# Will this change to a Trainium2 kernel pass its check?

The kernel runs 3 model parts in a row (bitnet, griffin, tinyllama) on the 8 cores of one Trainium2 chip. It is written with Tile and Bass and kept as a source tree under src/, which a build step joins into one file. The check builds it, runs it in the instruction-level simulator with the race detector on, and compares the outputs with a reference. The source before the change passes.

## The change

~~~diff
--- a/src/common/consts.py
+++ b/src/common/consts.py
@@ -8,6 +8,7 @@
         Item("ident", (P, P), BF, 0, last),
         Item("ident32", (P, P), F32, 0, last),
         Item("swap", (P, P), BF, 0, B_ATTN),
+        Item("mk", (1, 256), F32, 0, last),
         Item("ones", (P, 512), BF, 0, last),
         Item("ones32", (P, P), F32, 0, last),
         Item("tri", (P, P), BF, 0, last),
--- a/src/common/exchange.py
+++ b/src/common/exchange.py
@@ -1,8 +1,8 @@
 from src.common.arena import Item
 from src.common.dims import BF, CORES, F32, GROUPS, P
 from src.common.stages import LAST, LOAD
-SENDS = 40
-BUFFERS = {"ex_a": (P, 9216, BF), "ex_b": (P, 9216, BF), "ex_t": (48, 2560, BF), "ex_p0": (CORES, 320, F32), "ex_p1": (CORES, 512, F32)}
+SENDS = 48
+BUFFERS = {"ex_a": (P, 9216, BF), "ex_b": (P, 9216, BF), "ex_t": (48, 2560, BF), "ex_p0": (CORES, 320, F32), "ex_p1": (CORES, 512, F32), "ex_mk": (CORES, 256, F32)}
 ITEMS = [Item(n, (p, c), t, LOAD, LAST) for n, (p, c, t) in BUFFERS.items()]
 class Exchange:
     def __init__(self, tc, stack, arena):
--- a/src/schedule.py
+++ b/src/schedule.py
@@ -29,6 +29,10 @@
     stream.run("b_wqx", "b_wq", "b_rope", "b_wo", "b_wox", "b_wgu0", "b_wgu1", "b_xown", "b_xownb", "b_xext")
     load.gains(k)
     attend.masks(k)
+def mark(k, i, src):
+    m = k.ar.sb("mk")[:, 32 * i : 32 * i + 32]
+    k.nc.gpsimd.tensor_copy(m, src)
+    k.ex.stack(k.ar.sb("ex_mk")[:, 32 * i : 32 * i + 32], m)
 def later_columns(k):
     g_load.columns(k)
     t_load.columns(k)
@@ -53,6 +57,12 @@
         if i:
             heads[i - 1][2]()
         qkv.pick(k, i)
+    for i, n in enumerate(("b_wq", "b_wo", "b_wox", "b_wgu0", "b_wgu1")):
+        w = k.ar.sb(n)
+        mark(k, i, w[:1, w.shape[1] - 1, :32])
+    d = k.nc.dram_tensor("mkd", [8, 256], k.f32)
+    for i in range(5):
+        k.nc.sync.dma_start(out=d[:, 32 * i : 32 * i + 32], in_=k.ar.sb("ex_mk")[:, 32 * i : 32 * i + 32])
     for g in range(2):
         qkv.turn_keys(k, g)
     heads[2][2]()
~~~

## Review

The change adds five cross-core sends of weight corners and five reads of ex_mk. How does src/schedule.py order the mark block against the weight loads and the head steps?

~~~text
$ cat -n src/schedule.py | sed -n '1,80p'
1	from src.bitnet import attend, down, load, norm_in, out, qkv, up
2	from src.common import consts
3	from src.common.dims import ACT
4	from src.common.weave import Weave
5	from src.griffin import down as g_down
6	from src.griffin import enter, gates, proj, rates
7	from src.griffin import load as g_load
8	from src.griffin import out as g_out
9	from src.griffin import up as g_up
10	from src.tinyllama import attend as t_attend
11	from src.tinyllama import cache, tables
12	from src.tinyllama import enter as t_enter
13	from src.tinyllama import load as t_load
14	from src.tinyllama import out as t_out
15	from src.tinyllama import qkv as t_qkv
16	def start(k):
17	    nc, stream = k.nc, k.stream
18	    load.gains_in(k)
19	    nc.scalar.preload_act_table(ACT.Exp)
20	    k.read_index(nc.vector)
21	    consts.make(nc, k.ar)
22	    load.clear(k)
23	    stream.run(*(f"b_x{b}_{i}" for i in range(2) for b in range(3)), "b_wkv")
24	    k.read_index(nc.sync, nc.gpsimd)
25	    consts.warm(nc, k.ar, "warm7", 9)
26	    norm_in.gains(k)
27	    consts.warm(nc, k.ar, "warm7", 5)
28	    stream.fine = True
29	    stream.run("b_wqx", "b_wq", "b_rope", "b_wo", "b_wox", "b_wgu0", "b_wgu1", "b_xown", "b_xownb", "b_xext")
30	    load.gains(k)
31	    attend.masks(k)
32	def later_columns(k):
33	    g_load.columns(k)
34	    t_load.columns(k)
35	    k.cols.load("rows", "rows")
36	def tables_of_all(k):
37	    rates.columns(k)
38	    proj.zero_pad(k)
39	    proj.tap_matrices(k)
40	    tables.rotation(k)
41	    tables.masks(k)
42	    tables.zero_queries(k)
43	def first_projections(k):
44	    for g in range(3):
45	        qkv.kv(k, g)
46	    k.read_index(k.nc.scalar)
47	    norm_in.turn_rope(k)
48	    norm_in.rope_tables(k)
49	    heads = [qkv.queries(k, j) for j in (2, 0, 1)]
50	    for i, (sums, products, _) in enumerate(heads):
51	        sums()
52	        products()
53	        if i:
54	            heads[i - 1][2]()
55	        qkv.pick(k, i)
56	    for g in range(2):
57	        qkv.turn_keys(k, g)
58	    heads[2][2]()
59	def bitnet(k):
60	    def first_norm():
61	        out.rstd_sum(k, 0)
62	        up.pack_tails(k, 1)
63	    def first_spread():
64	        out.rstd_spread(k, 0)
65	        up.pack_tails(k, 2)
66	    start(k)
67	    norm_in.stats(k)
68	    norm_in.turn_x(k)
69	    norm_in.rstd(k)
70	    first_projections(k)
71	    attend.run(k, {1: lambda: None, 2: lambda: qkv.turn_keys(k, 2)})
72	    norm_in.residual(k)
73	    k.cols.turn("rows1", "b_s")
74	    k.nc.gpsimd.memset(k.ar.sb("b_wgut")[:], 0.0)
75	    out.run(k)
76	    k.stream.run("b_wgu2", after="mix")
77	    k.stream.run("b_wd", "b_wdt", "b_wdx", "b_wdtx")
78	    later_columns(k)
79	    up.pack_tails(k, 0)
80	    up.by_chunk(k, 0, {1: lambda: out.squares(k, 2), 7: first_norm, 13: first_spread})
~~~

The block stands between the head steps and qkv.turn_keys, before attend.run; the weights are streamed in start. How does src/common/exchange.py implement stack, semaphores, and the SENDS limit?

~~~text
$ cat -n src/common/exchange.py | sed -n '1,80p'
1	from src.common.arena import Item
2	from src.common.dims import BF, CORES, F32, GROUPS, P
3	from src.common.stages import LAST, LOAD
4	SENDS = 40
5	BUFFERS = {"ex_a": (P, 9216, BF), "ex_b": (P, 9216, BF), "ex_t": (48, 2560, BF), "ex_p0": (CORES, 320, F32), "ex_p1": (CORES, 512, F32)}
6	ITEMS = [Item(n, (p, c), t, LOAD, LAST) for n, (p, c, t) in BUFFERS.items()]
7	class Exchange:
8	    def __init__(self, tc, stack, arena):
9	        self.tc, self.scope, self.ar = tc, stack, arena
10	        self.bufs = [arena.sb(n)[:] for n in BUFFERS]
11	    def claim(self, buf):
12	        self.bufs.append(buf)
13	    def open(self):
14	        self.cc = self.scope.enter_context(self.tc.collective(replica_groups=GROUPS, shared_outs=self.bufs, sems=SENDS))
15	        self.free = list(self.cc.sems)
16	    def view(self, name, width, at=0, rows=None):
17	        buf = self.ar.sb(name)
18	        n = buf.shape[0] if rows is None else rows
19	        return buf[:n, at : at + CORES * width].rearrange("p (r f) -> p r f", r=CORES)
20	    def _send(self, every, mine, **pattern):
21	        sem = self.free.pop(0)
22	        inc = self.cc.remote_dma_broadcast_einops(every, mine, remote_sem=sem, **pattern)
23	        sent = self.cc.last_trigger
24	        self.cc.wait_inc(sem, inc, acquire=[every])
25	        return sent
26	    def gather(self, every, mine):
27	        return self._send(every, mine, repeat="R p f -> S p R f")
28	    def scatter(self, every, mine):
29	        return self._send(every, mine, rearrange="R p S f -> S p R f")
30	    def stack(self, every, mine):
31	        return self._send(every, mine, repeat="R p f -> S (R p) f")
~~~

Each send pops its own semaphore, and wait_inc acquires the whole destination slice, so receive counts are per send. Hazards to decide: placement of mk and ex_mk, the number of sends against SENDS, queue order, and reads of weight corners. How does src/common/stream.py gate, order and publish a load, and which bytes of the tile does it declare?

~~~text
$ cat -n src/common/stream.py | sed -n '1,80p'
1	from src.common.dims import row_bytes
2	from src.common.order import wait_for
3	RING = {"big": 10, "small": 1, "rows": 2}
4	LIMIT, MANY = 256 * 1024, 4
5	def cut(out, in_):
6	    if len(out.shape) < 3:
7	        return [(out, in_)]
8	    n, step = out.shape[1], out.shape[0] * row_bytes((1, *out.shape[2:]), out.dtype)
9	    if step > LIMIT and len(out.shape) == 3:
10	        width = out.shape[2] * LIMIT // step
11	        spans = [slice(a, min(a + width, out.shape[2])) for a in range(0, out.shape[2], width)]
12	        return [(out[:, i : i + 1, at], in_[:, i : i + 1, at]) for i in range(n) for at in spans]
13	    many = max(1, min(LIMIT // step, MANY))
14	    return [(out[:, a : min(a + many, n)], in_[:, a : min(a + many, n)]) for a in range(0, n, many)]
15	class Stream:
16	    def __init__(self, k, loads):
17	        self.k, self.loads, self.fine = k, loads, False
18	        self.sems = {q: [k.tc.alloc_semaphore(f"{q}{i}", fresh=True) for i in range(n)] for q, n in RING.items()}
19	        self.turn = dict.fromkeys(RING, 0)
20	    def run(self, *items, after=None, queue="big"):
21	        for item in items:
22	            self._load(item, after, queue)
23	            after = None
24	    def _load(self, item, after, queue):
25	        tc, tile = self.k.tc, self.k.ar.sb(item)
26	        pieces = self.loads[item](self.k, tile)
27	        if self.fine:
28	            pieces = [piece for pair in pieces for piece in cut(*pair)]
29	        section = self.issue(tile, pieces, queue)
30	        if after is not None:
31	            wait_for(tc, section, self.k.marks[after], "the exchange goes first")
32	    def issue(self, tile, pieces, queue):
33	        tc = self.k.tc
34	        engine = tc.nc.scalar if queue == "small" else tc.nc.sync
35	        sem = self.sems[queue][self.turn[queue] % RING[queue]]
36	        self.turn[queue] += 1
37	        with tc.tile_critical(done={(sem, 16 * len(pieces)): [tile[:]]}) as section:
38	            for out, in_ in pieces:
39	                engine.dma_start(out=out, in_=in_).then_inc(sem, 16)
40	        return section
~~~

Lines 33 to 39 of src/common/stream.py showed one critical section per weight on sync, publishing the whole tile on a ring of ten semaphores that later loads reuse. How does src/common/arena.py place mk and ex_mk, and does it reorder others?

~~~text
$ cat -n src/common/arena.py | sed -n '1,80p'
1	from dataclasses import dataclass
2	from src.common.dims import row_bytes
3	SBUF_BYTES = 206 * 1024
4	BANK_BYTES = 2048
5	BANKS = 8
6	ALIGN = 64
7	@dataclass(frozen=True)
8	class Item:
9	    name: str
10	    shape: tuple
11	    dtype: object
12	    first: int
13	    last: int
14	    copies: int = 1
15	    def one(self):
16	        return -(-row_bytes(self.shape, self.dtype) // ALIGN) * ALIGN
17	    def bytes(self):
18	        return self.one() * self.copies
19	def pack(items):
20	    placed, offsets = [], {}
21	    for it in sorted(items, key=lambda i: (-i.bytes(), i.first, i.name)):
22	        live = sorted((o, o + n) for o, n, a, b in placed if a <= it.last and it.first <= b)
23	        at = 0
24	        for lo, hi in live:
25	            if lo - at >= it.bytes():
26	                break
27	            at = max(at, hi)
28	        assert at + it.bytes() <= SBUF_BYTES, f"arena: no room for {it.name} at {at}, {it.bytes()} bytes"
29	        assert it.name not in offsets, f"arena: {it.name} is listed twice"
30	        offsets[it.name] = at
31	        placed.append((at, it.bytes(), it.first, it.last))
32	    return offsets
33	class Arena:
34	    def __init__(self, tc, stack, items, banks):
35	        self.items = {it.name: it for it in items}
36	        self.offsets = pack(items)
37	        self.pool = stack.enter_context(tc.sbuf_pool(name="arena", bufs=1))
38	        self.banks = stack.enter_context(tc.psum_pool(name="banks", bufs=1))
39	        self.plan = banks
40	        self.tiles, self.turn, self.made = {}, {}, 0
41	    def _tile(self, it, copy):
42	        self.made += 1
43	        tag = f"{it.name}_{self.made}"
44	        return self.pool.tile(list(it.shape), it.dtype, name=tag, tag=tag, offset=self.offsets[it.name] + copy * it.one())
45	    def sb(self, name):
46	        if name not in self.tiles:
47	            self.tiles[name] = self._tile(self.items[name], 0)
48	        return self.tiles[name]
49	    def next(self, name):
50	        it = self.items[name]
51	        n = self.turn.get(name, 0)
52	        self.turn[name] = n + 1
53	        return self._tile(it, n % it.copies)
54	    def bank(self, name, i, shape, dtype):
55	        k = self.plan[name][i % len(self.plan[name])]
56	        assert k * BANK_BYTES + row_bytes(shape, dtype) <= BANKS * BANK_BYTES, shape
57	        self.made += 1
58	        tag = f"bank{k}_{self.made}"
59	        return self.banks.tile(list(shape), dtype, name=tag, tag=tag, offset=k * BANK_BYTES)
~~~

Which lines declare the five weight tiles with their shapes and lives, which lines load them, and which lines read or write them?

~~~text
$ grep -rnE 'b_wq\b|b_wo\b|b_wox|b_wgu|b_wqx|f32\b|dram_tensor' src
src/griffin/down.py:11:        ps = ar.bank(f"g_down{h}", n, (P, 4, TH), k.f32)
src/griffin/down.py:22:        ps = ar.bank("g_sum", 2 * h + j, (P, TH), k.f32)
src/griffin/proj.py:13:        ps = k.ar.bank(banks, first + i, (P, TH), k.f32)
src/griffin/proj.py:40:    ps = ar.bank("g_conv", h, (P, 2, TH), k.f32)
src/schedule.py:29:    stream.run("b_wqx", "b_wq", "b_rope", "b_wo", "b_wox", "b_wgu0", "b_wgu1", "b_xown", "b_xownb", "b_xext")
src/schedule.py:74:    k.nc.gpsimd.memset(k.ar.sb("b_wgut")[:], 0.0)
src/schedule.py:76:    k.stream.run("b_wgu2", after="mix")
src/common/rank0.py:14:        self.rows = k.nc.dram_tensor(name, list(shape), BF)
src/common/kit.py:17:        self.f32, self.cores = F32, {}
src/tinyllama/attend.py:8:    s = ar.bank("t_s", rb, (P, KEYS), k.f32)
src/tinyllama/attend.py:35:    ps = ar.bank("t_mix", rb, (P, 4, E), k.f32)
src/tinyllama/qkv.py:8:    q, new, v = ar.bank("t_qkv", 0, (P, 4, NB), k.f32), ar.bank("t_qkv", 2, (P, NB), k.f32), ar.bank("t_qkv", 3, (NB, E), k.f32)
src/tinyllama/qkv.py:23:    turned = ar.bank("t_qkv", 1, (P, 2, 4, PAIRS), k.f32)
src/tinyllama/qkv.py:37:    turned = ar.bank("t_qkv", 2, (P, NB), k.f32)
src/tinyllama/out.py:14:        ps = ar.bank("t_out", j, (P, B), k.f32)
src/bitnet/down.py:23:        ps = ar.bank("b_down2" if g == 2 else "b_down", j, (P, n if j < 2 else n // 2), k.f32)
src/bitnet/norm_in.py:35:    ps = [ar.bank("b_x", i, (P, T), k.f32) for i in range(4)]
src/bitnet/norm_in.py:51:    rows = ar.bank("b_stat", 0, (P, T), k.f32)
src/bitnet/plan.py:25:    Item("b_wq", (P, CHUNKS, 256), BF, LOAD, B_Q),
src/bitnet/plan.py:26:    Item("b_wqx", (P, CHUNKS, P), BF, LOAD, B_ATTN),
src/bitnet/plan.py:27:    Item("b_wo", (P, CHUNKS, 256), BF, LOAD, B_OUT),
src/bitnet/plan.py:28:    Item("b_wox", (P, CHUNKS, P), BF, LOAD, B_OUT),
src/bitnet/plan.py:29:    Item("b_wgu0", (P, 8, 2 * FF_OWN), BF, LOAD, G_PROJ),
src/bitnet/plan.py:30:    Item("b_wgu1", (P, 8, 2 * FF_OWN), BF, LOAD, G_PROJ),
src/bitnet/plan.py:31:    Item("b_wgu2", (P, 4, 2 * FF_OWN), BF, LOAD, G_PROJ),
src/bitnet/plan.py:32:    Item("b_wgut", (P, CHUNKS, P), BF, B_ATTN, G_PROJ),
src/bitnet/up.py:16:    t = k.ar.sb(f"b_wgu{c % 2}")[:, c // 2] if c < 16 else k.ar.sb("b_wgu2")[:, c - 16]
src/bitnet/up.py:21:        src = k.ar.sb(f"b_wgu{part}")[:, :, i * FF_OWN + FF_BLOCKS * P : (i + 1) * FF_OWN]
src/bitnet/up.py:22:        k.nc.vector.tensor_copy(k.ar.sb("b_wgut")[:, chunks, 64 * i : 64 * i + FF_TAIL], src)
src/bitnet/up.py:27:        ps = held[j] = [ar.bank("b_up2" if early else "b_up", 2 * j + i, (P, n), k.f32) for i in range(2)]
src/bitnet/up.py:44:    ps = [[k.ar.bank("b_up", 2 * j + i, (P, size(g)), k.f32) for i in range(2)] for j in range(FF_BLOCKS)]
src/bitnet/up.py:58:    ps, out = k.ar.bank("b_tail", 0, (P, size(g)), k.f32), k.ar.sb(f"b_hidt{g}")
src/bitnet/up.py:59:    accumulate(k.nc, ps[:], [(k.ar.sb("b_wgut")[:, c, :], a) for c, a in moving(x2_landing(k, g), g)])
src/bitnet/attend.py:26:        self.s = ar.bank("b_s", self.n, (P, T), k.f32)
src/bitnet/attend.py:52:        mix = k.ar.bank("b_mix", 0, (P, P), k.f32)
src/bitnet/load.py:50:    "b_wq": first("bitnet_w_q", own), "b_wqx": first("bitnet_w_q", extra),
src/bitnet/load.py:53:    "b_wo": square("bitnet_w_o", own), "b_wox": square("bitnet_w_o", extra),
src/bitnet/load.py:54:    "b_wgu0": up(0), "b_wgu1": up(1), "b_wgu2": up(2),
src/bitnet/qkv.py:8:    ps, own = ar.bank("b_kv", g, (P, 2, KV_OWN), k.f32), ar.sb("b_kvrow")[:n, g]
src/bitnet/qkv.py:37:    ps = ar.bank("b_q", j, (P, T), k.f32)
(45 lines in all)
~~~

Line 21 of src/common/arena.py packs largest first, so two items live to the end with 1024 bytes each may move smaller items or run out at line 28. Line 17 of src/common/kit.py provides k.f32. Which bitnet tiles, b_wq among them, are listed with which lives?

~~~text
$ cat -n src/bitnet/plan.py | sed -n '1,80p'
1	from src.bitnet.config import CHUNKS, D, FF_BLOCKS, FF_OWN, FF_TAIL, HALF_T, KV_OWN, OWN, PIECES, RUN, T, TOKENS
2	from src.common.arena import Item
3	from src.common.dims import BF, CORES, F32, P
4	from src.common.stages import B_ATTN, B_DOWN, B_IN, B_KV, B_OUT, B_Q, B_UP, G_OUT, G_PROJ, LOAD, T_OUT
5	ITEMS = [
6	    *(Item(f"b_x{b}_{i}", (m, s.stop - s.start), BF, LOAD, B_IN) for b, (_, m) in enumerate(TOKENS) for i, s in enumerate(PIECES)),
7	    Item("b_junk", (P, 3, D), BF, B_IN, B_IN),
8	    Item("b_wkv", (P, 2, CHUNKS, KV_OWN), BF, LOAD, B_KV),
9	    Item("b_ga", (CHUNKS // RUN, RUN * P), BF, LOAD, B_IN),
10	    Item("b_ga32", (P, CHUNKS), F32, LOAD, B_IN),
11	    Item("b_kvrow", (P, 3, 2, KV_OWN), BF, B_KV, B_Q),
12	    Item("b_kvall", (P, 3, 2, 640), BF, B_Q, B_Q),
13	    Item("b_kv", (P, 3, 2, 2, P), BF, B_Q, B_ATTN),
14	    Item("b_xown", (P, 2, 256), BF, LOAD, B_ATTN),
15	    Item("b_xownb", (64, 256), BF, LOAD, B_ATTN),
16	    Item("b_xext", (64, 3, P), BF, LOAD, B_ATTN),
17	    Item("b_xT", (P, CHUNKS, T), BF, B_IN, B_ATTN),
18	    Item("b_xres", (P, OWN), F32, B_IN, B_OUT),
19	    Item("b_stat", (P, 16), F32, LOAD, B_DOWN),
20	    Item("b_rope", (P, 2, 3, 64), BF, LOAD, B_Q),
21	    Item("b_rstd", (P, T), F32, B_IN, B_Q),
22	    Item("b_cosq", (P, T), F32, B_IN, B_ATTN),
23	    Item("b_sinq", (P, T), F32, B_IN, B_ATTN),
24	    Item("b_turn", (P, T), BF, B_Q, B_ATTN, 6),
25	    Item("b_wq", (P, CHUNKS, 256), BF, LOAD, B_Q),
26	    Item("b_wqx", (P, CHUNKS, P), BF, LOAD, B_ATTN),
27	    Item("b_wo", (P, CHUNKS, 256), BF, LOAD, B_OUT),
28	    Item("b_wox", (P, CHUNKS, P), BF, LOAD, B_OUT),
29	    Item("b_wgu0", (P, 8, 2 * FF_OWN), BF, LOAD, G_PROJ),
30	    Item("b_wgu1", (P, 8, 2 * FF_OWN), BF, LOAD, G_PROJ),
31	    Item("b_wgu2", (P, 4, 2 * FF_OWN), BF, LOAD, G_PROJ),
32	    Item("b_wgut", (P, CHUNKS, P), BF, B_ATTN, G_PROJ),
33	    Item("b_wd", (P, CORES, FF_BLOCKS, 256), BF, B_Q, G_OUT),
34	    Item("b_wdx", (P, CORES, FF_BLOCKS, P), BF, B_OUT, G_OUT),
35	    Item("b_wdt", (FF_TAIL, CORES, 256), BF, B_Q, G_OUT),
36	    Item("b_wdtx", (FF_TAIL, CORES, P), BF, B_OUT, G_OUT),
37	    Item("b_krot", (P, 3, 2, P), BF, B_Q, B_Q),
38	    Item("b_ktmp", (P, 3, 4, 2, 64), BF, B_Q, B_Q),
39	    Item("b_kT", (P, 2, T), BF, B_Q, B_ATTN),
40	    Item("b_qT", (P, 2, T), BF, B_Q, B_ATTN),
41	    Item("b_qx", (P, HALF_T), BF, B_Q, B_ATTN),
42	    Item("b_masks", (64, 2, 192), BF, LOAD, B_IN),
43	    Item("b_maskx", (64, 192), BF, LOAD, B_ATTN),
44	    Item("b_p", (P, T), BF, B_ATTN, B_ATTN, 6),
45	    Item("b_pT", (P, 3, P), BF, B_ATTN, B_ATTN, 3),
46	    Item("b_soft", (P, 4), F32, B_ATTN, B_ATTN, 6),
47	    Item("b_mix", (P, OWN), BF, B_ATTN, B_OUT),
48	    Item("b_mixh", (P, CHUNKS, HALF_T), BF, B_OUT, B_OUT),
49	    *(Item(f"b_hidh{g}", (P, FF_BLOCKS, CORES, n // 2), BF, B_DOWN, G_OUT if g == 2 else B_DOWN) for g, (_, n) in enumerate(TOKENS)),
50	    *(Item(f"b_hidth{g}", (FF_TAIL, CORES, n // 2), BF, B_DOWN, G_OUT if g == 2 else B_DOWN) for g, (_, n) in enumerate(TOKENS)),
51	    Item("b_x2", (P, OWN), F32, B_OUT, G_OUT),
52	    Item("b_x2g", (P, OWN), BF, B_OUT, B_UP),
53	    Item("b_sq", (P, OWN), BF, B_OUT, B_UP),
54	    Item("b_part", (1, T), F32, B_OUT, B_UP),
55	    *(Item(f"b_rstd2_{g}", (P, n), F32, B_UP, G_PROJ if g == 2 else B_UP) for g, (_, n) in enumerate(TOKENS)),
56	    Item("b_act", (P, 3, P), F32, B_UP, G_PROJ, 3),
57	    *(Item(f"b_hid{g}", (P, FF_BLOCKS * n), BF, B_UP, G_OUT if g == 2 else B_DOWN) for g, (_, n) in enumerate(TOKENS)),
58	    *(Item(f"b_hidt{g}", (FF_TAIL, n), BF, B_UP, G_OUT if g == 2 else B_DOWN) for g, (_, n) in enumerate(TOKENS)),
59	    Item("b_y", (P, OWN), BF, B_UP, G_OUT),
60	    Item("b_yrow", (P, 3, 256), BF, B_DOWN, T_OUT),
61	    Item("b_yrowx", (64, 3, P), BF, B_DOWN, T_OUT),
62	]
63	BANKS = {
64	    "b_x": (0, 1, 2, 3), "b_stat": (4,), "b_tables": (5, 6), "b_kv": (7, 0, 1), "b_q": (2, 3, 7),
65	    "b_s": (0, 1), "b_turn": (2, 3), "b_mix": (4,),
66	    "b_out": (6, 7, 5), "b_up": (0, 1, 2, 3, 6, 7), "b_tail": (5,), "b_down": (6, 7, 4),
67	    "b_up2": (0, 1, 6, 7, 2, 3), "b_down2": (0, 7, 4), "b_rows": (4, 5),
68	}
~~~

In which numerical order do the stages LOAD, B_Q, B_ATTN, B_OUT, G_PROJ and LAST stand?

~~~text
$ cat -n src/common/stages.py | sed -n '1,60p'
1	LOAD, B_IN, B_KV, B_Q, B_ATTN, B_OUT, B_UP, B_DOWN, G_PROJ, G_GATE, G_OUT, G_UP, G_DOWN, T_QKV, T_ATTN, T_OUT = range(16)
2	LAST = T_OUT
~~~

Do the loads in src/bitnet/load.py fill the last chunk and its first 32 columns in partition 0 of each of the five weight tiles?

~~~text
$ cat -n src/bitnet/load.py | sed -n '1,80p'
1	from concourse import bass
2	from src.bitnet.config import CHUNKS, FF_BLOCKS, FF_OWN, HALF_T, KV_OWN, PIECES, RUN, T
3	from src.common.dims import CORES, P, blocks
4	def chunks(w, cols):
5	    return w[:, cols].rearrange("(k p) n -> p k n", p=P)
6	def in_runs(w, cols):
7	    return w.rearrange("(a p b) n -> p a b n", p=P, b=RUN)[:, :, :, cols]
8	def by_run(t):
9	    return t.rearrange("p (a b) n -> p a b n", b=RUN)
10	def own(k):
11	    return bass.ds(k.core(k.nc.sync).id * 256, 256)
12	def extra(k):
13	    return bass.ds(k.core(k.nc.sync).quad * P + 2048, P)
14	def x_rows(b, piece):
15	    a, m = blocks(T)[b]
16	    return lambda k, t: [(t[:], k.ins["bitnet_x"][a : a + m, PIECES[piece]])]
17	def rope(k, t):
18	    pieces = []
19	    for i, name in enumerate(("bitnet_cos", "bitnet_sin")):
20	        pieces += [(t[:, i, :2, :], k.ins[name][:256].rearrange("(b p) n -> p b n", p=P)), (t[:64, i, 2, :], k.ins[name][256:T])]
21	    return pieces
22	def x_extra(k, t):
23	    x, half, m = k.ins["bitnet_x"][:, extra(k)], k.core(k.nc.sync).half, HALF_T // 5
24	    both = x[:256].rearrange("(g p) n -> p g n", g=2)[bass.ds(half * 2 * m, 2 * m)]
25	    return [(t[:, :2, :], both), (t[:m, 2, :], x[256:T][bass.ds(half * m, m)])]
26	def square(name, cols):
27	    return lambda k, t: [(t[:], chunks(k.ins[name], cols(k)))]
28	def first(name, cols):
29	    return lambda k, t: [(by_run(t[:])[:, a], in_runs(k.ins[name], cols(k))[:, a]) for a in range(CHUNKS // RUN)]
30	def up(part):
31	    def pieces(k, t):
32	        out = []
33	        for i, name in enumerate(("bitnet_w_gate", "bitnet_w_up")):
34	            w = k.ins[name]
35	            rows = w[:2048].rearrange("(r j p) n -> j p r n", j=2, p=P)[part] if part < 2 else chunks(w[2048:], slice(0, FF_OWN))
36	            out.append((t[:, :, i * FF_OWN : (i + 1) * FF_OWN], rows))
37	        return out
38	    return pieces
39	def down(cols, tail):
40	    def pieces(k, t):
41	        w = k.ins["bitnet_w_down"].rearrange("(r f) n -> r f n", f=FF_OWN)
42	        if tail:
43	            return [(t[:], w[:, FF_BLOCKS * P :, :].rearrange("r p n -> p r n")[:, :, cols(k)])]
44	        body = w[:, : FF_BLOCKS * P, :].rearrange("r (j p) n -> p r j n", p=P)
45	        return [(t[:, r], body[:, r, :, cols(k)]) for r in range(CORES)]
46	    return pieces
47	LOADS = {
48	    **{f"b_x{b}_{i}": x_rows(b, i) for b in range(3) for i in range(2)}, "b_rope": rope,
49	    "b_wkv": lambda k, t: [(by_run(t[:, s]), in_runs(k.ins[f"bitnet_w_{n}"], slice(0, KV_OWN))) for s, n in enumerate("kv")],
50	    "b_wq": first("bitnet_w_q", own), "b_wqx": first("bitnet_w_q", extra),
51	    "b_xown": lambda k, t: [(t[:], k.ins["bitnet_x"][:256, own(k)].rearrange("(b p) n -> p b n", p=P))],
52	    "b_xownb": lambda k, t: [(t[:], k.ins["bitnet_x"][256:T, own(k)])], "b_xext": x_extra,
53	    "b_wo": square("bitnet_w_o", own), "b_wox": square("bitnet_w_o", extra),
54	    "b_wgu0": up(0), "b_wgu1": up(1), "b_wgu2": up(2),
55	    "b_wd": down(own, False), "b_wdt": down(own, True), "b_wdx": down(extra, False), "b_wdtx": down(extra, True),
56	}
57	def gains_in(k):
58	    t = k.ar.sb("b_ga")
59	    k.stream.issue(t, [(t[:], k.ins["bitnet_g_a"].rearrange("(a n) -> a n", n=RUN * P))], "small")
60	def gains(k):
61	    gm, core = k.ins["bitnet_g_m"].rearrange("(k p) -> k p", p=P), k.core(k.nc.sync)
62	    k.cols.add("b_gm", gm[bass.ds(core.id * 2, 2), :])
63	    k.cols.add("b_gm", gm[bass.ds(core.quad + 16, 1), :])
64	    k.cols.load("rows1", "rows")
65	def clear(k):
66	    nc, ar = k.nc, k.ar
67	    nc.gpsimd.memset(ar.sb("b_rope")[64:, :, 2, :], 0.0)
~~~

Each of the five weight tiles is filled whole by lines 26 to 38 of src/bitnet/load.py, so the corners are defined. Memory fit and semaphore supply stay open. Which lines in src/griffin build every Item with its shape, type and life, so the packing of lines 19 to 32 of src/common/arena.py can be worked through?

~~~text
$ grep -rnE 'Item\(|ITEMS|items\(' src/griffin
src/griffin/plan.py:5:ITEMS = [
src/griffin/plan.py:6:    Item("g_wu", (P, CHUNKS, 256), BF, B_UP, G_PROJ),
src/griffin/plan.py:7:    Item("g_wy", (P, CHUNKS, 256), BF, B_UP, G_PROJ),
src/griffin/plan.py:8:    Item("g_wr", (P, CHUNKS, 256), BF, B_UP, G_GATE),
src/griffin/plan.py:9:    Item("g_wi", (P, CHUNKS, 256), BF, B_UP, G_GATE),
src/griffin/plan.py:10:    Item("g_wo", (P, CHUNKS, 256), BF, B_UP, G_OUT),
src/griffin/plan.py:11:    Item("g_wg", (P, CHUNKS, FF_OWN), BF, G_GATE, G_UP),
src/griffin/plan.py:12:    Item("g_wm", (P, CHUNKS, FF_OWN), BF, B_DOWN, G_UP),
src/griffin/plan.py:13:    Item("g_wd", (P, FF_BLOCKS, D), BF, G_OUT, G_DOWN),
src/griffin/plan.py:14:    Item("g_col", (P, 32), F32, B_UP, G_DOWN),
src/griffin/plan.py:15:    Item("g_xg", (P, OWN), BF, B_UP, G_PROJ),
src/griffin/plan.py:16:    Item("g_sq", (P, OWN), BF, B_UP, G_OUT),
src/griffin/plan.py:17:    Item("g_part", (1, 2 * T), F32, B_UP, G_UP),
src/griffin/plan.py:18:    Item("g_rstd", (P, T), F32, G_PROJ, G_PROJ),
src/griffin/plan.py:19:    Item("g_rstd0", (P, TH), F32, G_UP, G_UP),
src/griffin/plan.py:20:    Item("g_rstd1", (P, TH), F32, G_UP, G_UP),
src/griffin/plan.py:21:    Item("g_diag", (P, TAPS, 2, P), BF, B_UP, G_PROJ),
src/griffin/plan.py:22:    Item("g_pad", (P, 2, T + TAPS - 1), BF, B_UP, G_PROJ),
src/griffin/plan.py:23:    Item("g_tmp", (P, TH), F32, G_PROJ, G_UP, 8),
src/griffin/plan.py:24:    Item("g_side", (P, 2, T), F32, G_PROJ, G_GATE),
src/griffin/plan.py:25:    Item("g_u", (P, 2, T), F32, G_PROJ, G_GATE),
src/griffin/plan.py:26:    Item("g_ub", (P, OWN), BF, G_PROJ, G_GATE),
src/griffin/plan.py:27:    Item("g_gate", (P, 6, TH), F32, G_GATE, G_GATE, 4),
src/griffin/plan.py:28:    Item("g_trail", (P, 2, T), F32, G_GATE, G_GATE),
src/griffin/plan.py:29:    Item("g_mix", (P, OWN), BF, G_GATE, G_OUT),
src/griffin/plan.py:30:    Item("g_x2", (P, OWN), F32, G_OUT, G_DOWN),
src/griffin/plan.py:31:    Item("g_x2g", (P, OWN), BF, G_OUT, G_UP),
src/griffin/plan.py:32:    Item("g_part0", (P, CORES, OWN_H), BF, G_UP, G_DOWN),
src/griffin/plan.py:33:    Item("g_part1", (P, CORES, OWN_H), BF, G_UP, G_DOWN),
src/griffin/plan.py:34:    Item("g_hid0", (P, FF_BLOCKS * TH), BF, G_UP, G_DOWN),
src/griffin/plan.py:35:    Item("g_hid1", (P, FF_BLOCKS * TH), BF, G_UP, G_DOWN),
src/griffin/plan.py:36:    Item("g_y", (P, OWN), BF, G_DOWN, T_OUT),
src/griffin/plan.py:37:    Item("g_yrow", (P, 2, 256), BF, G_DOWN, T_OUT),
src/griffin/load.py:7:LOADS = {f"g_{item}": weight(f"griffin_w_{name}") for item, name in WEIGHTS.items()}
~~~

Which items does the tinyllama part list, with which lives and sizes?

~~~text
$ grep -rnE 'Item\(|ITEMS|items\(' src/tinyllama
src/tinyllama/plan.py:5:ITEMS = [
src/tinyllama/plan.py:6:    Item("t_k", (P, NB, SC * E), BF, G_UP, G_DOWN),
src/tinyllama/plan.py:7:    Item("t_kT", (P, PAIRS, S), BF, G_DOWN, T_ATTN),
src/tinyllama/plan.py:8:    Item("t_v", (P, NB, SC * E), BF, G_UP, T_ATTN),
src/tinyllama/plan.py:9:    Item("t_wq", (P, CHUNKS, G * E), BF, G_UP, T_QKV),
src/tinyllama/plan.py:10:    Item("t_wk", (P, CHUNKS, 2 * E), BF, G_UP, T_QKV),
src/tinyllama/plan.py:11:    Item("t_wk1", (P, CHUNKS, E), BF, G_UP, T_QKV),
src/tinyllama/plan.py:12:    Item("t_wv", (P, CHUNKS, E), BF, G_UP, T_QKV),
src/tinyllama/plan.py:13:    Item("t_rot", (P, 2, E), BF, B_UP, T_QKV),
src/tinyllama/plan.py:14:    Item("t_rot32", (P, 3, 2, E), F32, B_UP, B_UP),
src/tinyllama/plan.py:15:    Item("t_maskn", (P, 2, NB), BF, B_UP, T_ATTN),
src/tinyllama/plan.py:16:    Item("t_mask4", (P, 4), F32, B_UP, T_ATTN),
src/tinyllama/plan.py:17:    Item("t_mask16", (P, 16), F32, B_UP, B_UP),
src/tinyllama/plan.py:18:    Item("t_xg", (P, 2, B), BF, G_DOWN, T_QKV),
src/tinyllama/plan.py:19:    Item("t_sq", (P, 2 * B), BF, G_DOWN, T_QKV),
src/tinyllama/plan.py:20:    Item("t_part", (1, B), F32, G_DOWN, T_QKV),
src/tinyllama/plan.py:21:    Item("t_mine", (CORES, NB), F32, T_QKV, T_QKV),
src/tinyllama/plan.py:22:    Item("t_x", (P, CHUNKS, NB), BF, T_QKV, T_QKV),
src/tinyllama/plan.py:23:    Item("t_stat", (P, 8), F32, T_QKV, T_ATTN),
src/tinyllama/plan.py:24:    Item("t_rstd", (P, NB), F32, T_QKV, T_QKV),
src/tinyllama/plan.py:25:    Item("t_qb", (P, 4, NB), BF, T_QKV, T_QKV),
src/tinyllama/plan.py:26:    Item("t_kb", (P, NB), BF, T_QKV, T_QKV),
src/tinyllama/plan.py:27:    Item("t_qs", (P, QUADS, 2, 32), BF, B_UP, T_ATTN),
src/tinyllama/plan.py:28:    Item("t_knew", (P, NB), BF, T_QKV, T_ATTN),
src/tinyllama/plan.py:29:    Item("t_vnew", (NB, E), BF, T_QKV, T_ATTN),
src/tinyllama/plan.py:30:    Item("t_p", (P, 2, KEYS), BF, T_ATTN, T_ATTN),
src/tinyllama/plan.py:31:    Item("t_pT", (P, SC + 1, ROWS), BF, T_ATTN, T_ATTN),
src/tinyllama/plan.py:32:    Item("t_pick", (P, 2, 4 * E), F32, T_ATTN, T_ATTN),
src/tinyllama/plan.py:33:    Item("t_mix", (P, 2, E), BF, T_ATTN, T_ATTN),
src/tinyllama/plan.py:34:    Item("t_soft0", (P, 4), F32, T_ATTN, T_ATTN),
src/tinyllama/plan.py:35:    Item("t_soft1", (P, 4), F32, T_ATTN, T_ATTN),
src/tinyllama/plan.py:36:    Item("t_wo", (P, CHUNKS, 256), BF, G_DOWN, T_OUT),
src/tinyllama/plan.py:37:    Item("t_yT", (P, 2, B), BF, T_OUT, T_OUT),
src/tinyllama/plan.py:38:    Item("t_y", (B, 2, D // 2), BF, T_OUT, T_OUT),
src/tinyllama/plan.py:39:    Item("t_mixT", (P, 4, NB), BF, T_ATTN, T_OUT),
~~~

Which numeric constants, among them T, D, OWN, FF_OWN and TH, do the config files set?

~~~text
$ grep -rnE '^[A-Z][A-Z_0-9, ]* = ' src
src/main.py:18:EIGHT = ("core_a", "core_b", "hbm")
src/griffin/config.py:1:T, D = 256, 2048
src/griffin/config.py:2:HALVES, TH = 2, 128
src/griffin/config.py:3:CHUNKS = D // 128
src/griffin/config.py:4:OWN = 2 * T
src/griffin/config.py:5:OWN_H = 2 * TH
src/griffin/config.py:6:EPS = 1e-6
src/griffin/config.py:7:TAPS = 4
src/griffin/config.py:8:RATE = 8.0
src/griffin/config.py:9:FF_OWN = 512
src/griffin/config.py:10:FF_BLOCKS = FF_OWN // 128
src/griffin/plan.py:5:ITEMS = [
src/griffin/plan.py:39:BANKS = {
src/griffin/load.py:3:COLUMNS = ("g_a", "b_y", "b_u", "rate", "b_r", "b_i", "b_o", "g_m")
src/griffin/load.py:4:WEIGHTS = {"wu": "u", "wy": "y", "wr": "r", "wi": "i", "wo": "o", "wg": "mgate", "wm": "mup", "wd": "mdown"}
src/griffin/load.py:7:LOADS = {f"g_{item}": weight(f"griffin_w_{name}") for item, name in WEIGHTS.items()}
src/common/stages.py:1:LOAD, B_IN, B_KV, B_Q, B_ATTN, B_OUT, B_UP, B_DOWN, G_PROJ, G_GATE, G_OUT, G_UP, G_DOWN, T_QKV, T_ATTN, T_OUT = range(16)
src/common/stages.py:2:LAST = T_OUT
src/common/rank0.py:5:NODE = 128
src/common/rank0.py:6:FABRIC = fabric_of("TRN2")
src/common/arena.py:3:SBUF_BYTES = 206 * 1024
src/common/arena.py:4:BANK_BYTES = 2048
src/common/arena.py:5:BANKS = 8
src/common/arena.py:6:ALIGN = 64
src/common/dims.py:2:CORES = 8
src/common/dims.py:3:GROUPS = [list(range(CORES))]
src/common/dims.py:4:P = 128
src/common/dims.py:5:BF = mybir.dt.bfloat16
src/common/dims.py:6:F32 = mybir.dt.float32
src/common/dims.py:7:ACT = mybir.ActivationFunctionType
src/common/dims.py:8:ALU = mybir.AluOpType
src/common/dims.py:9:AXIS_X = mybir.AxisListType.X
src/common/stream.py:3:RING = {"big": 10, "small": 1, "rows": 2}
src/common/stream.py:4:LIMIT, MANY = 256 * 1024, 4
src/common/consts.py:4:MASKED = -(2.0**100)
src/common/consts.py:5:BANKS = {"warm0": (0,), "warm4": (4,), "warm7": (7,)}
src/common/exchange.py:4:SENDS = 40
src/common/exchange.py:5:BUFFERS = {"ex_a": (P, 9216, BF), "ex_b": (P, 9216, BF), "ex_t": (48, 2560, BF), "ex_p0": (CORES, 320, F32), "ex_p1": (CORES, 512, F32)}
src/common/exchange.py:6:ITEMS = [Item(n, (p, c), t, LOAD, LAST) for n, (p, c, t) in BUFFERS.items()]
src/tinyllama/config.py:1:B, D = 48, 2048
(79 lines in all)
~~~

Which sizes T, D, CHUNKS, OWN and FF_OWN does the bitnet configuration set?

~~~text
$ cat -n src/bitnet/config.py | sed -n '1,40p'
1	T, D = 320, 2560
2	CHUNKS = D // 128
3	RUN = 4
4	PIECES = (slice(0, 1024), slice(1024, D))
5	HEAD = 128
6	TOKENS = ((0, 128), (128, 128), (256, 64))
7	HALF_T = T // 2
8	SCALE = 0.088388348
9	EPS = 1e-6
10	OWN = 2 * T + HALF_T
11	KV_OWN = 80
12	FF = 3456
13	FF_OWN = FF // 8
14	FF_BLOCKS = FF_OWN // 128
15	FF_TAIL = FF_OWN - 128 * FF_BLOCKS
16	NEXT_T, NEXT_D = 256, 2048
~~~

Working lines 21 to 32 of arena.py puts ex_mk at 194176 and mk at 195200, likely fitting. The semaphore supply stays open. Does the changed kernel pass?

## Verdict

1. The change adds mk and ex_mk (256 F32, 1024 bytes each per partition), raises SENDS from 40 to 48, and adds five Pool copies, five sends and five sync DMAs.
2. Memory: arena.py 21 to 32 packs by size, then life. Worked by hand, ex_mk lands at 194176 and mk at 195200, with the fullest stages being B_DOWN and G_PROJ; the limit is 206 * 1024 = 210944. The smaller items were only estimated, so fit is likely. Both lives run to the end, so nothing shares their bytes.
3. Source reads: load.py 26 to 38 fills the five weights whole; stream.py 37 publishes each tile under done, so Tile adds the Pool wait. b_wq lives to B_Q, the stage of the block.
4. Send and arrival: exchange.py 21 to 24 pops one slot per send and acquires its own slice, so no other increment meets the count. ex_mk is in BUFFERS, hence in shared_outs. Slices 32 * i are disjoint and sent once.
5. Order: the sends wait on loads traced in start, which wait on no send; b_wgu2 waits on mix, traced later. No cycle appears on these lines.
6. Slots: five more sends against eight more slots. The total semaphore supply was not read; a refusal or shortage there is the main open risk, weighed as unlikely.

Forecast: passes.

## The check

~~~text
tile_stack_bitnet_griffin_tinyllama.py: 45 modules, 1752 lines
Relative error of output 0 in the simulator: 5.371e-03
Relative error of output 1 in the simulator: 6.940e-03
Relative error of output 2 in the simulator: 7.062e-03
1 passed
~~~

## What the pass rests on

The run answered that the kernel passes, with 1 passed and relative errors up to 7.062e-03, so the slot bound and memory did not stop it. This patch asks: does the arrival wait on ex_mk, line 24 of src/common/exchange.py, guard the five sync DMAs that read it?

The acquire=[every] of wait_inc in line 24 of src/common/exchange.py makes the sync DMAs that read ex_mk wait until the rows of all peers have arrived. The patch keeps the same sends, slots and counts for the five marks, but names each slice under acquire_for_writing, which holds later writes and not reads. The DMAs into mkd then likely read ex_mk on the strength of this core's own send alone, unordered with the remote writes of the peers.

~~~diff
--- a/src/schedule.py
+++ b/src/schedule.py
@@ -32,7 +32,9 @@
 def mark(k, i, src):
     m = k.ar.sb("mk")[:, 32 * i : 32 * i + 32]
     k.nc.gpsimd.tensor_copy(m, src)
-    k.ex.stack(k.ar.sb("ex_mk")[:, 32 * i : 32 * i + 32], m)
+    every, sem = k.ar.sb("ex_mk")[:, 32 * i : 32 * i + 32], k.ex.free.pop(0)
+    inc = k.ex.cc.remote_dma_broadcast_einops(every, m, remote_sem=sem, repeat="R p f -> S (R p) f")
+    k.ex.cc.wait_inc(sem, inc, acquire_for_writing=[every])
 def later_columns(k):
     g_load.columns(k)
     t_load.columns(k)
~~~

The build should complete, and the race detector likely stops the run with a RaceCondition between a sync DMA read of ex_mk and a peer's remote write; an uninitialized read of ex_mk is the less likely form.

~~~text
tile_stack_bitnet_griffin_tinyllama.py: 45 modules, 1754 lines
E   concourse.bass_interp.WorkerRaceCondition: Worker process crashed during simulation: 2 (exit code 1), 3 (exit code 1), 5 (exit code 1)
E   Worker 2 raised bass_rust.RaceCondition: Multi-core race on ex_mk_6_105: prior op issued by core 1, current op issued by core 1 (detected on core 1)
E   READ(ex_mk_6_105) without proper synchronization with prior op WRITE(ex_mk_6_105) that updates collective_3_88 to 2, but this READ only waited on collective_3_88 >= 0. The current op is SDMA packets on HWDGE queue of SP (qSPDynamicHW) engines 0,1,2,3,4,5,6,7 (#54 on engine 0).
E   Prior Instruction I-669 :  PL RemoteDMABroadcastHostgenTriggerAnt wait:S[Pool_88]>=16 out=[dt.float32@ex_mk_6_105_set:[[256, 8], [1, 32]]] in=[dt.float32@mk_73_667_set:[[256, 1], [1, 32]]] contiguous_bytes=128 remote_sem=120 remote_sem_name=collective_3_88 local_sem_update=SyncUpdate(sync_type='semaphore', id=168, ant_name='DMAHOSTGEN0_88', update_mode='sem-add-imm', update_value=16, update_reg=None) src_stride_d=0 src_stride_i=0 src_stride_j=0 dst_stride_s=262144 dst_stride_i=0 dst_stride_j=0 dim_i=1 dim_j=1 dst_shared=False cce=0 cce_dtype=0 replica_group_size=8 port_peer_only=False  layer=timed_kernel
E   Current Instruction I-683 :  SP DMACopy wait:S[DMAHOSTGEN0_88]>=32 out=[dt.float32@mkd_set:[[256, 8], [1, 32]]] in=[dt.float32@ex_mk_6_105_set:[[256, 8], [1, 32]]] queue=qSPDynamicHW mode=Copy oob_is_err=True cce_op=AluOpType.bypass single_packet=False ant_dge_precooked=True  update:S[DMAHW0_88]+=16 layer=timed_kernel
E   Prior WRITE AP: PhysicalAccessPattern(ap=[[256, 1], [1, 32]], offset=256, dtype=dt.float32, dynamic_ap_info=None, memref='ex_mk_6_105', memsetref='ex_mk_6_105_set', shape_register=None, bass_ap=None)
E   Current READ AP: PhysicalAccessPattern(ap=[[256, 8], [1, 32]], offset=0, dtype=dt.float32, dynamic_ap_info=None, memref='ex_mk_6_105', memsetref='ex_mk_6_105_set', shape_register=None, bass_ap=None)
E   Shadow view of prior WRITE:424
E   Shadow view of current READ:436
E   Prior Instruction Traceback:
E     File "test_sim_stack_bitnet_griffin_tinyllama.py", line 1161, in test_tile_stack_bitnet_griffin_tinyllama
E       _rtest()
E     File "test_sim_stack_bitnet_griffin_tinyllama.py", line 867, in test_tile_stack_bitnet_griffin_tinyllama
E       _ret = tile_stack_bitnet_griffin_tinyllama_kernel(tc, ins, outs)
E     File "src/main.py:34, in tile_stack_bitnet_griffin_tinyllama_kernel
E       schedule__run(common_kit__Kit(tc, stack, ins, outs, arena, {**bitnet_load__LOADS, **griffin_load__LOADS, **tinyllama_load__LOADS}))
E     File "src/schedule.py:151, in schedule__run
E       schedule__griffin(k, schedule__bitnet(k))
E     File "src/schedule.py:82, in schedule__bitnet
E       schedule__first_projections(k)
E     File "src/schedule.py:64, in schedule__first_projections
E       schedule__mark(k, i, w[:1, w.shape[1] - 1, :32])
E     File "src/schedule.py:36, in schedule__mark
E       inc = k.ex.cc.remote_dma_broadcast_einops(every, m, remote_sem=sem, repeat="R p f -> S (R p) f")
E     File "concourse/tile.py", line 989, in remote_dma_broadcast_einops
E     File "concourse/bass.py", line 830, in remote_dma_broadcast_einops
E   Current Instruction Traceback:
E     File "test_sim_stack_bitnet_griffin_tinyllama.py", line 1161, in test_tile_stack_bitnet_griffin_tinyllama
E       _rtest()
E     File "test_sim_stack_bitnet_griffin_tinyllama.py", line 867, in test_tile_stack_bitnet_griffin_tinyllama
E       _ret = tile_stack_bitnet_griffin_tinyllama_kernel(tc, ins, outs)
E     File "src/main.py:34, in tile_stack_bitnet_griffin_tinyllama_kernel
E       schedule__run(common_kit__Kit(tc, stack, ins, outs, arena, {**bitnet_load__LOADS, **griffin_load__LOADS, **tinyllama_load__LOADS}))
E     File "src/schedule.py:151, in schedule__run
E       schedule__griffin(k, schedule__bitnet(k))
E     File "src/schedule.py:82, in schedule__bitnet
E       schedule__first_projections(k)
E     File "src/schedule.py:67, in schedule__first_projections
E       k.nc.sync.dma_start(out=d[:, 32 * i : 32 * i + 32], in_=k.ar.sb("ex_mk")[:, 32 * i : 32 * i + 32])
E   caused by RuntimeError: in instruction I-683: OpDebugInfo(OpDebugInfoData { op_name: None, tensorizer_id: None, filename: Some("tile_stack_bitnet_griffin_tinyllama.py"), lineno: Some(1589), bass_funcname: Some("schedule__first_projections"), kernel_name: Some("test_tile_stack_bitnet_griffin_tinyllama:timed_kernel"), 
E   (The other workers' errors are in this exception's `raised`, and on stderr.)
1 failed
~~~

## Why

In src/common/exchange.py, line 24 names each send's landing slice in acquire=, so the five sync DMAs in src/schedule.py that read ex_mk wait for the arrivals counted on that send's slot. The changed kernel passed. The later patch kept sends, slots and counts and named the slices under acquire_for_writing instead. Worker 2 then raised RaceCondition: the DMA into mkd read ex_mk after waiting for DMAHOSTGEN0_88 >= 32, but for collective_3_88 only >= 0, while the write, from a broadcast that core 1 itself issued, raised that semaphore to 2. The runs do not isolate the arena placement, the 48 slots or the wait for the weights.

In these runs, landing slices named in acquire= held, and ex_mk slices named in acquire_for_writing alone left a DMA that reads them racing with the broadcast.

Read before the verdict: src/schedule.py:1-80, src/common/exchange.py:1-80, src/common/stream.py:1-80, src/common/arena.py:1-80, src/bitnet/plan.py:1-80, src/common/stages.py:1-60, src/bitnet/load.py:1-80, src/bitnet/config.py:1-40.
